# Will this change to a Trainium2 kernel pass its check?

The kernel runs 3 model parts in a row (wan, longf, mobilellm) on the 8 cores of one Trainium2 chip. It is written with Tile and Bass and kept as a source tree under src/, which a build step joins into one file. The check builds it, runs it in the instruction-level simulator with the race detector on, and compares the outputs with a reference. The source before the change passes.

## The change

~~~diff
--- a/src/common/exchange.py
+++ b/src/common/exchange.py
@@ -81,6 +81,27 @@
                 engine.wait_ge(t.line.sent, t.leave)
             engine.clobber_nop([engine.lower_ap(s if _is_ap(s) else s[:]) for s in srcs])
             engine.nop().then_inc(gone, 1)
+    def report(self, arena):
+        nc = self.nc
+        if not hasattr(self, "rep"):
+            self.rep_sent = self.tc.alloc_semaphore("rep_sent", fresh=True)
+            self.rep_n = 0
+            self.rep_dst, self.rep_src = arena["rep_dst"], arena["rep_src"]
+            nc.gpsimd.memset(self.rep_src[:], 0.0)
+        self.rep_n += 1
+        self.rep = [None] + [self.tc.alloc_semaphore(f"rep{q}_{self.rep_n}_recv", fresh=True) for q in range(1, 8)]
+        posted = self.local("posted")
+        with self.tc.tile_critical(done={(posted, 1): [self.rep_dst, self.rep_src]}):
+            for arm in nc.gpsimd.switch_core_id(n=N_ARMS):
+                r = arm.logical % RANKS
+                if r == 0:
+                    for q in (1, 2, 3, 4, 5, 6, 7):
+                        nc.gpsimd.wait_ge(self.rep[q], 1)
+                    nc.gpsimd.sem_inc(self.rep_sent, 1)
+                else:
+                    nc.gpsimd.remote_dma(self.rep_dst[r:r + 1, 8 * self.rep_n - 8:8 * self.rep_n], self.rep_src[0:1, :], remote_sem=self.rep[r], local_sem=self.rep_sent, **self._peer(arm, r, 0, 1))
+            nc.gpsimd.nop().then_inc(posted, 1)
+        self.open[f"rep{self.rep_n}"] = Transfer(Line(None, self.rep_sent), 0, self.rep_n, [], [self.rep_src])
     def clear(self, tiles):
         cleared = self.local("cleared")
         with self.tc.tile_critical(done={(cleared, 1): tiles}):
--- a/src/longf/handover.py
+++ b/src/longf/handover.py
@@ -14,7 +14,9 @@
     def table(r):
         g, s = divmod(r, 2)
         return [Send(2 * to + s, dst[:, b:b + n], blocks[:, here:here + n]) for to, b, here, n in pieces(g, 256, 160, FIRST)]
-    return ctx.net.post("l_in", table, [dst], [blocks])
+    t = ctx.net.post("l_in", table, [dst], [blocks])
+    ctx.net.report(ctx.arena)
+    return t
 def receive(ctx, sent):
     nc, x, dst = ctx.nc, ctx.arena["l_x"], ctx.arena["l_in"]
     ctx.net.land(sent, nc.vector)
--- a/src/wan/layer.py
+++ b/src/wan/layer.py
@@ -36,6 +36,7 @@
     yield from proj.heads(ctx, "w_k", lambda k: a["hT"][:, :, k, :], lambda i: vec.col("g_kn", i), lambda i: a["bg"][:, 6 + i:7 + i],
                           lambda i: vec.col("b_k", i), sq, done)
     t = proj.post_key_sums(ctx, "kstat", sq, "kstat", "kstat_in")
+    ctx.net.report(a)
     start.more_vectors(ctx)
     start.source_vectors(ctx)
     fetch_more()
@@ -52,6 +53,7 @@
     yield from proj.values(ctx, "w_v", lambda t, k: a["hT"][:, t, k, :], a["v_own"])
     ctx.v_sent = ctx.net.gather("v", *ctx.v_in, a["v_own"])
     clear_first(ctx)
+    ctx.net.report(a)
     ctx.arrivals = [*ctx.net.forward(ctx.k_sent), *ctx.net.forward(ctx.v_sent)]
     yield
 def queries(ctx):
@@ -104,6 +106,7 @@
                    [(gate, None), (pieces, None)], [(out[0], 1)], [(out[0], 1), (keep, 1)], [(out[0], 1), (keep, 1)], [(out[0], 1), (keep, None)]):
         play((look, 1), *beside, (look, 1))
     play((out[0], None), (query[0], 1))
+    net.report(a)
     net.retire(nc.tensor, "k_near", "k_far", "k_hop", "v_near", "v_far", "v_hop")
     mix2, xb2 = [a.next("mixT") for _ in range(2)], [a.next("x2") for _ in range(2)]
     seek = [cross.attend(ctx, t, cq[t], stat[t], stat_in[t], rc[t], mix2[t]) for t in range(2)]
@@ -116,6 +119,7 @@
          (seek[1], 3), (out2[0], 1), (seek[1], 1), (out2[0], 1), (seek[1], 1), (out2[0], 1), (norm[0], 1), (seek[1], 1), (norm[0], 1),
          (seek[1], None), (out2[1], 1), (norm[0], 2), (out2[1], 1), (norm[0], 1), (out2[1], 1), (norm[0], 1), (out2[1], 1),
          (norm[0], 1))
+    net.report(a)
     up = [ffn.up(ctx, t, h2[t]) for t in range(2)]
     play((up[0], 1), (out2[1], 2), (up[0], 1), (out2[1], 1), (norm[1], 1), (up[0], 1), (norm[1], 3),
          (up[0], 1), (norm[1], None), (up[0], None), (up[1], 1), (ffn.halve(ctx, 0, xb2[0]), None), (prepare, 1),
--- a/src/wan/plan.py
+++ b/src/wan/plan.py
@@ -16,7 +16,7 @@
         Buf("mod_own", (128, 6), F32, s, "w_att", copies=2), Buf("mod_rows", (6, 128), F32, s, "w_att", copies=2),
         Buf("mods_rows", (48, 128), F32, s, "w_att", copies=2), Buf("mods", (128, 72), F32, s, "w_down"),
         Buf("mod_plus", (128, 2, KT), F32, s, "w_up"), Buf("mod_bias", (128, 3, KT), F32, s, "w_down"),
-        *(Buf(f"x_rows{t}", (128, 1536), BF16, s, "w_q") for t in range(2)), Buf("hello", (1, 8), F32, s, "m_out", copies=2), Buf("n_rows", (128, 2, 1536), BF16, s, "w_mod"),
+        *(Buf(f"x_rows{t}", (128, 1536), BF16, s, "w_q") for t in range(2)), Buf("hello", (1, 8), F32, s, "m_out", copies=2), Buf("rep_dst", (8, 64), F32, s, "m_out"), Buf("rep_src", (1, 8), F32, s, "m_out"), Buf("n_rows", (128, 2, 1536), BF16, s, "w_mod"),
         Buf("bn", (128, 2, 3, 6), F32, s, s), Buf("mv", (128, 2, 2), F32, s, s),
         Buf("nT", (128, 2, KT, 128), BF16, s, "w_mod"),
         Buf("memT", (128, KT, MEM), BF16, "w_att", "w_att"),
~~~

## Review

The diff adds a report method to src/common/exchange.py that builds Transfer and Line objects, waits on rep semaphores and increments rep_sent. How do the neighbouring methods of the class use Transfer, local, open, _peer and the sent semaphore, and what does retire do with an entry of open?

~~~text
$ cat -n src/common/exchange.py | sed -n '1,80p'
1	from dataclasses import dataclass
2	from concourse.replica_groups import get_cc_xor_peer_info
3	N_ARMS = 128
4	RANKS = 8
5	@dataclass
6	class Send:
7	    to: int
8	    out: object
9	    src: object
10	    engines: int = 16
11	    def count(self, rank):
12	        return min(self.engines, 16 if (self.to ^ rank) < 4 else 8)
13	@dataclass
14	class Line:
15	    recv: object
16	    sent: object
17	    arrived: int = 0
18	    left: int = 0
19	@dataclass
20	class Transfer:
21	    line: Line
22	    arrive: int
23	    leave: int
24	    dsts: list
25	    srcs: list
26	def _mask(full, n):
27	    bits = [b for b in range(16) if full >> b & 1][:n]
28	    return sum(1 << b for b in bits)
29	class Net:
30	    def __init__(self, tc):
31	        self.tc, self.nc, self.open, self.shared = tc, tc.nc, {}, {}
32	        self.lines, self.turn, self.pairs, self.owed = 0, 0, [[], []], []
33	    def _peer(self, arm, rank, to, n):
34	        p = get_cc_xor_peer_info(arm.logical, rank ^ to, node_id_4=arm.node_id_4)
35	        return dict(pid=p.peer_pid, routing_id=p.peer_routing_id, dma_engine_mask=_mask(p.peer_dma_mask, n))
36	    def local(self, name):
37	        if name not in self.shared:
38	            self.shared[name] = self.tc.alloc_semaphore("net_" + name)
39	        return self.shared[name]
40	    def line(self, name):
41	        self.lines += 1
42	        return Line(*(self.tc.alloc_semaphore(f"{name}{self.lines}_{end}", fresh=True) for end in ("recv", "sent")))
43	    def post(self, name, table, dsts, srcs, after=None, line=None):
44	        nc = self.nc
45	        sends = {r: table(r) for r in range(RANKS)}
46	        arrive = {r: sum(s.count(q) for q in sends for s in sends[q] if s.to == r) for r in range(RANKS)}
47	        leave = {r: sum(s.count(r) for s in sends[r]) for r in range(RANKS)}
48	        line = line or self.line(name)
49	        all_in, all_out = max(arrive.values()), max(leave.values())
50	        line.arrived, line.left = line.arrived + all_in, line.left + all_out
51	        t = Transfer(line, line.arrived, line.left, dsts, srcs)
52	        posted = self.local("posted")
53	        with self.tc.tile_critical(done={(posted, 1): srcs + dsts}):
54	            if after is not None:
55	                nc.gpsimd.wait_ge(after.line.recv, after.arrive)
56	            for arm in nc.gpsimd.switch_core_id(n=N_ARMS):
57	                r = arm.logical % RANKS
58	                for s in sends[r]:
59	                    nc.gpsimd.remote_dma(s.out, s.src, remote_sem=line.recv, local_sem=line.sent, **self._peer(arm, r, s.to, s.count(r)))
60	                for sem, short in ((line.recv, all_in - arrive[r]), (line.sent, all_out - leave[r])):
61	                    if short:
62	                        nc.gpsimd.sem_inc(sem, short)
63	            nc.gpsimd.nop().then_inc(posted, 1)
64	        self.open[name] = t
65	        return t
66	    def land(self, t, engine):
67	        here = self.local(f"here_{engine.engine.name}")
68	        with self.tc.tile_critical(done={(here, 1): t.dsts}):
69	            engine.wait_ge(t.line.recv, t.arrive)
70	            engine.clobber_nop([engine.lower_ap(d if _is_ap(d) else d[:]) for d in t.dsts])
71	            engine.nop().then_inc(here, 1)
72	        t.dsts = []
73	    def owe(self, name):
74	        self.owed.append(name)
75	    def retire(self, engine, *names):
76	        names, self.owed = [*self.owed, *names], []
77	        ts = [self.open.pop(name) for name in names]
78	        srcs, gone = [s for t in ts for s in t.srcs], self.local(f"gone_{engine.engine.name}")
79	        with self.tc.tile_critical(done={(gone, 1): srcs}):
80	            for t in ts:
~~~

Lines 43-83 of post and retire show Transfer entries stored in self.open and popped by name, with a wait on line.sent for t.leave. The diff stores rep entries with a leave of rep_n and allocates seven fresh semaphores per report. What do the rest of exchange.py's methods do, and which of them touches open, sent or recv?

~~~text
$ cat -n src/common/exchange.py | sed -n '80,150p'
80	            for t in ts:
81	                engine.wait_ge(t.line.sent, t.leave)
82	            engine.clobber_nop([engine.lower_ap(s if _is_ap(s) else s[:]) for s in srcs])
83	            engine.nop().then_inc(gone, 1)
84	    def clear(self, tiles):
85	        cleared = self.local("cleared")
86	        with self.tc.tile_critical(done={(cleared, 1): tiles}):
87	            for t in tiles:
88	                last = self.nc.gpsimd.memset(t[:], 0.0)
89	            last.then_inc(cleared, 1)
90	            self.nc.gpsimd.wait_ge(cleared, 1)
91	    def hello(self, arena):
92	        dst, src = arena.next("hello"), arena.next("hello")
93	        self.nc.gpsimd.memset(src[:], 0.0)
94	        return self.swap("hello", dst, src)
95	    def swap(self, name, dst, src, line=None):
96	        return self.post(name, lambda r: [Send(r ^ 1, dst[:], src[:])], [dst], [src], line=line)
97	    def pair_lines(self, n):
98	        mine = self.pairs[self.turn]
99	        self.turn = 1 - self.turn
100	        while len(mine) < n:
101	            mine.append(self.line("pair"))
102	        return mine[:n]
103	    def gather(self, name, near, far, hop, src):
104	        far_t = self.post(name + "_far", lambda r: [Send(r ^ 4, far[:], src[:])], [far], [src])
105	        near_t = self.post(name + "_near", lambda r: [Send(r ^ 2, near[:], src[:])], [near], [src])
106	        return name, far, hop, near_t, far_t
107	    def forward(self, gathered):
108	        name, far, hop, near_t, far_t = gathered
109	        hop_t = self.post(name + "_hop", lambda r: [Send(r ^ 2, hop[:], far[:])], [hop], [far], after=far_t)
110	        return near_t, far_t, hop_t
111	def _is_ap(x):
112	    return hasattr(x, "ap")
~~~

Lines 84-110 show that hello, swap, gather and forward all go through post and that the methods read there have no special case for a name. Whether rep entries of open are ever popped is not shown. Which lines of src/ call retire, owe, open, handover or hello, and so decide when rep_sent is waited on?

~~~text
$ grep -rnE 'retire\(|\.owe\(|\.open\b|handover|hello|\.land\(|Net\(|alloc_semaphore|\.clear\(' src
src/wan/proj.py:42:    ctx.net.land(t, nc.vector)
src/wan/proj.py:44:    ctx.net.owe(name)
src/wan/proj.py:55:    ctx.net.land(t, nc.vector)
src/wan/proj.py:57:    ctx.net.owe(name)
src/wan/layer.py:9:    hello = ctx.net.hello(ctx.arena)
src/wan/layer.py:17:    ctx.stream.hold(ctx.net, hello, ctx.mod_sent[2])
src/wan/layer.py:21:    drain(mod.land(ctx, 0, ctx.nc.tensor))
src/wan/layer.py:74:    yield from mod.land(ctx, 24, ctx.nc.tensor)
src/wan/layer.py:79:    ctx.net.owe("source")
src/wan/layer.py:93:        net.land(t, nc.tensor)
src/wan/layer.py:102:        net.land(t, nc.tensor)
src/wan/layer.py:107:    net.retire(nc.tensor, "k_near", "k_far", "k_hop", "v_near", "v_far", "v_hop")
src/wan/source.py:57:    ctx.net.land(sent, nc.vector)
src/wan/plan.py:19:        *(Buf(f"x_rows{t}", (128, 1536), BF16, s, "w_q") for t in range(2)), Buf("hello", (1, 8), F32, s, "m_out", copies=2), Buf("n_rows", (128, 2, 1536), BF16, s, "w_mod"),
src/wan/mod.py:37:    ctx.net.land(t, engine)
src/wan/mod.py:44:    ctx.net.owe(f"mod{n}")
src/mobilellm/handover.py:5:from src.longf.handover import BLOCK, pieces
src/mobilellm/handover.py:19:    ctx.net.land(sent, nc.scalar)
src/mobilellm/layer.py:15:    ctx.net.clear(ctx.m_kv_in)
src/mobilellm/layer.py:34:    ctx.net.land(ctx.m_share_sent, nc.vector)
src/mobilellm/layer.py:37:        ctx.net.land(t, ctx.nc.sync)
src/mobilellm/layer.py:44:    net.land(ctx.m_sent, nc.tensor)
src/mobilellm/layer.py:45:    net.retire(nc.tensor, "m_in", "m_rows")
src/mobilellm/layer.py:47:    net.retire(nc.tensor, "m_kv")
src/mobilellm/layer.py:48:    net.land(rows_sent, nc.vector)
src/schedule.py:10:from src.longf import handover as longf_handover
src/schedule.py:16:from src.mobilellm import handover as mobilellm_handover
src/schedule.py:29:    ctx.net, ctx.tables = Net(tc), Tables(nc)
src/schedule.py:38:                chain(longf.prepare(ctx), mobilellm.prepare(ctx)), lambda: handed.append(longf_handover.send(ctx)))
src/schedule.py:40:        longf.run(ctx, handed[0], chain(rest, wan_output.rows(ctx)), lambda: handed.append(mobilellm_handover.send_columns(ctx)))
src/schedule.py:42:        rows = mobilellm_handover.send_rows(ctx)
src/schedule.py:43:        h = mobilellm_handover.columns(ctx, handed[1])
src/schedule.py:48:                ctx.net.land(t, nc.sync)
src/schedule.py:52:    ctx.net.retire(nc.sync, *list(ctx.net.open))
src/common/stream.py:19:        self.sems = [tc.alloc_semaphore(f"ring{i}") for i in range(SLOTS + MORE)]
src/common/exchange.py:31:        self.tc, self.nc, self.open, self.shared = tc, tc.nc, {}, {}
src/common/exchange.py:38:            self.shared[name] = self.tc.alloc_semaphore("net_" + name)
src/common/exchange.py:42:        return Line(*(self.tc.alloc_semaphore(f"{name}{self.lines}_{end}", fresh=True) for end in ("recv", "sent")))
src/common/exchange.py:64:        self.open[name] = t
src/common/exchange.py:75:    def retire(self, engine, *names):
(56 lines in all)
~~~

The grep of src/ shows src/schedule.py:52 retires every name still in open on nc.sync, so rep1 and later would be waited on there; other listed retire calls name other transfers. Hazards to decide: rep_sent counts reached by several sends, rank 0's blocking waits on gpsimd, rep_dst and rep_src memory, and semaphore supply. In what order does src/schedule.py run the stages and handovers?

~~~text
$ cat -n src/schedule.py | sed -n '20,56p'
20	from src.wan import layer as wan
21	from src.wan import output as wan_output
22	from src.wan import plan as wan_plan
23	from src.wan import start as wan_start
24	def run(tc, ins, outs, sbuf, psum):
25	    nc = tc.nc
26	    stages = wan_plan.STAGES + longf_plan.STAGES + mobilellm_plan.STAGES
27	    arena = Arena(sbuf, [*ring_bufs(stages, "w_cross"), *consts.bufs(stages), *wan_plan.bufs(), *longf_plan.bufs(stages[0]), *mobilellm_plan.bufs(stages[0])], stages)
28	    ctx = Ctx(nc, tc, ins, outs, arena, Banks(psum))
29	    ctx.net, ctx.tables = Net(tc), Tables(nc)
30	    holds = [nc.dram_tensor(f"y{i}_hold", shape, BF16) for i, shape in enumerate(([1024, 1536], [640, 768]))]
31	    with tc.manual_schedule():
32	        wan_start.tokens(ctx)
33	        ctx.rank = nc.partition_id()
34	        ctx.stream = Stream(tc, arena, wan_plan.loads(ins, ctx.rank) + longf_plan.loads(ins) + mobilellm_plan.loads(ins), "w_up.4")
35	        ctx.consts = consts.Consts(ctx)
36	        handed = []
37	        rest = wan.run(ctx, lambda c: (longf_qkv.halo_buffers(c), mobilellm.clear_first(c)), lambda: (longf_start.fetches(ctx), mobilellm_start.fetches(ctx)),
38	                chain(longf.prepare(ctx), mobilellm.prepare(ctx)), lambda: handed.append(longf_handover.send(ctx)))
39	        mobilellm.clear_shares(ctx)
40	        longf.run(ctx, handed[0], chain(rest, wan_output.rows(ctx)), lambda: handed.append(mobilellm_handover.send_columns(ctx)))
41	        longf_output.rows(ctx)
42	        rows = mobilellm_handover.send_rows(ctx)
43	        h = mobilellm_handover.columns(ctx, handed[1])
44	        held = wan_output.send(ctx, holds[0]), longf_output.send(ctx, holds[1])
45	        def stores():
46	            ctx.stream.ahead(99)
47	            for i, t in enumerate(held):
48	                ctx.net.land(t, nc.sync)
49	                store(ctx, outs[i][:, :], holds[i][:, :])
50	        mobilellm.run(ctx, h, rows, stores)
51	        mobilellm.store_rows(ctx)
52	    ctx.net.retire(nc.sync, *list(ctx.net.open))
~~~

The calls to retire end at src/schedule.py:52, where all open names are drained. The diff's remote_dma calls give rep_sent as local_sem on each report, and its Transfers give wait thresholds of 1, 2 and so on. Which files of lib/concourse define the race checks on semaphores?

~~~text
$ grep -rnE '[Ss]emaphore.?[Rr]ace|SemRace|sem_race|race_detect|RaceDetector' lib/concourse
(library or docs, not printed)
~~~

Line 52 does drain all of open on nc.sync after every stage, so the waits for rep_sent at 1, 2 and up run there in posting order; the lib listing named race_detector.pyi with a SemaphoreRace class at line 42, no rule yet. Which docs/ lines state how the detector treats a wait below the final count and several DMAs on one semaphore?

~~~text
$ grep -rnE '[Ss]emaphore race|SemaphoreRace|local_sem|same semaphore|different increments|remote_dma' docs
(library or docs, not printed)
~~~

The docs lines point to docstrings and to docs/trainium-docs/engines/05-dma-engines.md:181 and 303, without a rule for a wait met by several sends. The earlier lib listing pointed to race_detector.pyi, class SemaphoreRace at line 42. What does that stub say of the conditions for a semaphore race on waits and increments?

~~~text
$ cat -n lib/concourse/race_detector.pyi | sed -n '1,80p'
(library or docs, not printed)
~~~

The stub, lines 1-80 of race_detector.pyi, names the class and completion proofs tied to a remote DMA identifier, without a rule, so several sends reaching one rep_sent count stays open. Which docs lines say whether DMAs that increment one semaphore complete in any order, and what a wait on a partial count then means to the race check?

~~~text
$ grep -rnE '(semaphore|wait|count).{0,160}(any order|out of order|in order|out-of-order|race detector|partial|in flight|which of|whichever)' docs/trainium-docs
(nothing)
~~~

That pattern matched nothing under docs/trainium-docs, so the rule stays unshown. The stub read earlier mentions completion proofs tied to remote_dma_id. In lib/concourse, which comments or docstrings explain what is ordered among remote DMA sends on one local_sem, or what count of increments each send adds?

~~~text
$ grep -rnE '(local_sem|remote_sem).{0,100}(increment|order|race|complet|wait)|(increment|wait).{0,100}(local_sem|ambiguous|out of order)|[Aa]mbiguous (wait|increment|semaphore)' lib/concourse
(library or docs, not printed)
~~~

The listing points to open_sends.py:2 and 654 and tile.py:650-778 for local_sem, and to kernels rdh_ag_then_fold.py:481 and 495, which wait on growing multiples of one send's count; no rule for unordered sends was shown. Which lines of lib/concourse say when a wait short of the final total is reported as a SemaphoreRace?

~~~text
$ grep -rnE 'SemaphoreRace|[Ss]emaphore race|semaphore.{0,60}(unordered|not ordered|overshoot|in flight|any of|either of)|(race detector|detector).{0,120}(increment|semaphore)' lib/concourse
(library or docs, not printed)
~~~

The grep pointed to race_detector.py:1, a module docstring on semaphore synchronisation, besides integration.py:438 and the stub already seen; the rule itself was not on the printed lines. For rep_sent, counted by up to five sends per core and waited on at src/schedule.py:52, what does that docstring say about waits, increments and their order?

~~~text
$ cat -n lib/concourse/race_detector.py | sed -n '1,60p'
(library or docs, not printed)
~~~

race_detector.py:1-29 holds a docstring, re-exports and two type aliases, so the rule was not shown there. The earlier grep pointed to integration.py:438 in kernels/custom_comms, a remark on when the detector rejects a further signal on the same semaphores. What, if anything, must a core wait on before it sends again on one local semaphore, as report does with rep_sent?

~~~text
$ cat -n lib/concourse/kernels/custom_comms/integration.py | sed -n '395,455p'
(library or docs, not printed)
~~~

The integration.py lines showed one wait for the total of all local sends; the docstring around line 438 speaks of the barrier semaphores of rdh_group_entry. They did not show a general rule for local_sem. rep_sent weighs most: does the check report a semaphore race on its partial waits?

## Verdict

1. The diff adds five reports: four in src/wan/layer.py and one in src/longf/handover.py. Ranks 1 to 7 send to rank 0; rank 0 waits on gpsimd for seven arrivals.
2. Before, post (exchange.py:43-65) took a line from self.line or from its caller, and retire (75-83) waited on line.sent.
3. Receive counts: each report allocates seven fresh semaphores, one per sender, so no other report reaches them.
4. Deadlock: rank 0 waits in a block that each sender reaches at the same place in the program. Earlier posts stand ahead on gpsimd, so a cycle is unlikely; the scheduler's order was not read.
5. Memory: each sender has its own row of rep_dst and each report its own eight columns; 5 x 8 = 40 of 64 columns. rep_src is set once and then read. Arena space and semaphore supply were not read and stay open.
6. Send counts: all reports of a core share rep_sent. Nothing in report waits for an earlier send before the next one. The Transfers stay in open until src/schedule.py:52, where nc.sync waits for 1, 2, 3, 4 and 5 after all posts. The wait for 1 can be met by the increment of a later send, as no line read puts a wait on rep_sent between the sends. Queue order with one DMA engine may order them; no line read shows that the detector credits it.
7. This risk weighs most: likely a semaphore race.

Forecast: semaphore race.

## The check

~~~text
tile_stack_wan_longf_mobilellm.py: 49 modules, 2011 lines
E   concourse.bass_interp.WorkerRaceCondition: Worker process crashed during simulation: 8 (exit code 1)
E   Worker 8 raised bass_rust.SemaphoreRace: SP (I-36016) waits for semaphore $130 rep_sent >= 1, which can be met by Pool (I-2190) (incremented it to 1) and also by Pool (I-18552) (incremented it to 5): on hardware the wait may pass after either.
1 failed
~~~

## Finding the cause

Worker 8 raised SemaphoreRace, since the SP wait for rep_sent >= 1 can be met by Pool increments to 1 and to 5. One open entry for all reports would leave a single wait for the final total. Does that version pass the check?

The message names SP's wait for rep_sent >= 1 and two Pool instructions, I-2190 (increment to 1) and I-18552 (increment to 5). The last line of report stores each Transfer under its own name, rep1 to rep5, with leave equal to rep_n, and all five share rep_sent. src/schedule.py:52 hands every name in open to retire on nc.sync, and exchange.py:81 waits for 1, then 2 and on to 5, after all five sends were posted. report puts no wait on rep_sent between the sends, so on worker 8 the wait for 1 may pass on the increment of the last send instead of the first. The f"rep{self.rep_n}" key added by the change keeps these partial waits. Under one key the last Transfer replaces the earlier ones, and the wait is for the total of 5.

~~~diff
--- a/src/common/exchange.py
+++ b/src/common/exchange.py
@@ -101,7 +101,7 @@
                 else:
                     nc.gpsimd.remote_dma(self.rep_dst[r:r + 1, 8 * self.rep_n - 8:8 * self.rep_n], self.rep_src[0:1, :], remote_sem=self.rep[r], local_sem=self.rep_sent, **self._peer(arm, r, 0, 1))
             nc.gpsimd.nop().then_inc(posted, 1)
-        self.open[f"rep{self.rep_n}"] = Transfer(Line(None, self.rep_sent), 0, self.rep_n, [], [self.rep_src])
+        self.open["rep"] = Transfer(Line(None, self.rep_sent), 0, self.rep_n, [], [self.rep_src])
     def clear(self, tiles):
         cleared = self.local("cleared")
         with self.tc.tile_critical(done={(cleared, 1): tiles}):
~~~

The check likely passes: the five reports remain, and the closing retire waits once, for rep_sent >= 5, which needs all five increments on each core. The receive semaphores stay separate per report and sender, so likely no other wait is ambiguous.

~~~text
tile_stack_wan_longf_mobilellm.py: 49 modules, 2011 lines
Relative error of output 0 in the simulator: 4.532e-03
Relative error of output 1 in the simulator: 6.809e-03
Relative error of output 2 in the simulator: 7.194e-03
1 passed
~~~

## Why

In src/common/exchange.py, report gives all five reports one semaphore, rep_sent, but the change stored each under its own name in open, with leave running from 1 to 5. report itself puts no wait on rep_sent between its sends. At src/schedule.py:52, after all five reports in the program, retire waits on nc.sync for each count in turn. The run on the changed kernel raised SemaphoreRace on worker 8: the SP wait for rep_sent >= 1 could be met by the Pool increment to 1 or by the one to 5. With the single key "rep" as the one edit, one wait for 5 is left, and the check passed; the runs do not test the waits for 2, 3 and 4 apart. In these runs, a wait for the first of five increments of one semaphore, placed after all five in the program, failed, while one wait for their total held.

Read before the verdict: src/common/exchange.py:1-80, src/common/exchange.py:80-150, src/schedule.py:20-56, lib/concourse/race_detector.pyi:1-80, lib/concourse/race_detector.py:1-60, lib/concourse/kernels/custom_comms/integration.py:395-455.
